# Will this change to a Trainium2 kernel pass its check?

The kernel runs 3 model parts in a row (beit, dsv2, gptneo) on the 8 cores of one Trainium2 chip. It is written with Tile and Bass and kept as a source tree under src/, which a build step joins into one file. The check builds it, runs it in the instruction-level simulator with the race detector on, and compares the outputs with a reference. The source before the change passes.

## The change

~~~diff
--- a/src/beit/attention.py
+++ b/src/beit/attention.py
@@ -1,32 +1,34 @@
 from concourse import mybir
+from src.beit.qkv import values
 from src.common.consts import first_column
 from src.common.order import NUMBER
 from src.common.sems import RING
 from src.common.softmax import attend
 ACT = mybir.ActivationFunctionType
-def run(nc, arena, c, t, s, at, values):
+SCORES = (0, 1, 2, 6)
+def run(nc, arena, c, t, s, at):
     bv = first_column("beit_b_v")
+    own = (slice(0, 64), slice(64, 128))
     for n in (NUMBER["beit.hank0"], NUMBER["beit.hank1"]):
         nc.tensor.wait_ge(s.ring[n % RING], 16 * (n // RING + 1))
-    def scores(n):
-        h, i = n // 4, n % 4
-        own, q = slice(h * 64, h * 64 + 64), slice(i * 128, (i + 1) * 128)
-        lo = 384 - 128 * i
-        nc.tensor.matmul(arena.bank(n % 3), c.flip[:], t.hank[:, h, lo:lo + 512], start=True, stop=False)
-        nc.tensor.matmul(arena.bank(n % 3), t.qT[own, q], t.kT[own, :], start=False, stop=True).then_inc(s.pe, 1)
-    def mix(h):
-        own = slice(h * 64, h * 64 + 64)
+    def scores(tiles):
+        for n in tiles:
+            lo = 384 - 128 * (n // 2)
+            nc.tensor.matmul(arena.bank(SCORES[n % 4]), c.flip[:], t.hank[:, n % 2, lo:lo + 512], start=True, stop=False)
+        for n in tiles:
+            q = slice(n // 2 * 128, n // 2 * 128 + 128)
+            nc.tensor.matmul(arena.bank(SCORES[n % 4]), t.qT[own[n % 2], q], t.kT[own[n % 2], :], start=False, stop=True).then_inc(s.pe, 1)
+    def mix(_):
         for r in range(4):
-            mm = nc.tensor.matmul(arena.banks[4 + h][own, :], t.v[:, r, own], t.pt[:, h, r, :], start=r == 0, stop=r == 3)
+            for h in range(2):
+                mm = nc.tensor.matmul(arena.banks[4][own[h], :], t.v[:, r, own[h]], t.pt[:, h, r, :], start=r == 0, stop=r == 3)
         mm.then_inc(s.pe, 1)
-    def leave(h):
-        own = slice(h * 64, h * 64 + 64)
-        nc.scalar.activation(t.mixT[own, :], arena.banks[4 + h][own, :], ACT.Identity,
-                             bias=c.cols_a[own, bv:bv + 1], scale=1.0).then_inc(s.act, 1)
-    nc.tensor.wait_ge(s.dve, at[2])
+    def leave(_):
+        nc.scalar.activation(t.mixT[:], arena.bank(4), ACT.Identity, bias=c.cols_a[:, bv:bv + 1], scale=1.0).then_inc(s.act, 1)
+    nc.tensor.wait_ge(s.dve, at[2] - 1)
     nc.tensor.wait_ge(s.act, at[1])
-    at, left = attend(nc, arena, c, s, at, [512] * 8, scores, t.p, t.small[:, 8:40], (3, 7),
-                      lambda n: t.pt[:, n // 4, :, n % 4 * 128:n % 4 * 128 + 128], (0, 1, 2, 4, 5, 6), {0: (5, (2, 3)), 1: (8, (6, 7))}, mix, leave, 6,
-                      lambda at: values(nc, arena, t, s, at))
+    at, left = attend(nc, arena, c, s, at, [512] * 8, SCORES, 2, scores, t.p, t.small[:, 8:40], (3, 7),
+                      lambda n: t.pt[:, n % 2, :, n // 2 * 128:n // 2 * 128 + 128], (0, 1, 2, 4, 5, 6), {0: (8, (6, 7))}, mix, leave,
+                      None, lambda n, pe, act: values(nc, arena, t, s, n, pe, act))
     return at
 
--- a/src/beit/qkv.py
+++ b/src/beit/qkv.py
@@ -19,25 +19,30 @@
             mm = nc.tensor.matmul(arena.bank(bank), w[:, k, :], t.hT[:, k, :], start=k == 0, stop=k == 7)
             if k == 7:
                 mm.then_inc(s.pe, 1)
-    for n, group in enumerate("ab"):
-        turn_columns(nc, arena, c, s, group, 7 - n)
-        nc.vector.wait_ge(s.pe, pe + 3 + n)
-        keep_columns(nc, arena, c, s, group, 7 - n)
+    turn_columns(nc, arena, c, s, "a", 7)
+    turn_columns(nc, arena, c, s, "b", 3)
+    nc.vector.wait_ge(s.pe, pe + 3)
+    keep_columns(nc, arena, c, s, "a", 7)
     nc.vector.wait_ge(s.dve, dve + 1)
     nc.vector.tensor_scalar(t.qT[:], arena.bank(4), c.cols_a[:, bq:bq + 1], config.SCALE, ALU.add, ALU.mult).then_inc(s.dve, 1)
+    nc.vector.wait_ge(s.pe, pe + 4)
+    keep_columns(nc, arena, c, s, "b", 3)
     nc.scalar.wait_ge(s.dve, dve + 1)
     nc.scalar.activation(t.kT[:], arena.bank(5), ACT.Identity, bias=c.cols_a[:, bk:bk + 1], scale=1.0).then_inc(s.act, 1)
     return pe + 4, act + 1, dve + 3, pool
-def values(nc, arena, t, s, at):
-    pe, act, dve, pool = at
-    load = NUMBER["beit.wv"]
-    nc.tensor.wait_ge(s.ring[load % RING], 16 * (load // RING + 1))
-    for r in range(4):
-        for k in range(8):
-            mm = nc.tensor.matmul(arena.bank(7)[:, r * 128:(r + 1) * 128], t.hT[:, k, r * 128:(r + 1) * 128], t.wv[:, k, :],
-                                  start=k == 0, stop=k == 7)
+def values(nc, arena, t, s, r, pe, act):
+    if r == 0:
+        load = NUMBER["beit.wv"]
+        nc.tensor.wait_ge(s.ring[load % RING], 16 * (load // RING + 1))
+    if r > 3:
+        return pe, act
+    for k in range(8):
+        mm = nc.tensor.matmul(arena.bank(5)[:, r * 128:(r + 1) * 128], t.hT[:, k, r * 128:(r + 1) * 128], t.wv[:, k, :],
+                              start=k == 0, stop=k == 7)
+    if r < 3:
+        return pe, act
     mm.then_inc(s.pe, 1)
     nc.scalar.wait_ge(s.pe, pe + 1)
-    nc.scalar.copy(t.v[:, :, :], arena.bank(7).rearrange("p (r e) -> p r e", r=4)).then_inc(s.act, 1)
-    return pe + 1, act + 1, dve, pool
+    nc.scalar.copy(t.v[:, :, :], arena.bank(5).rearrange("p (r e) -> p r e", r=4)).then_inc(s.act, 1)
+    return pe + 1, act + 1
 
--- a/src/beit/stages.py
+++ b/src/beit/stages.py
@@ -36,9 +36,9 @@
         consts.load_first(nc, c, s, k.ins)
         consts.load_columns(nc, c, s, k.ins)
         at = norm_in.run(nc, arena, c, t, s)
-        done.update({(s.dve, at[2] + 1): [c.cols_a[:]], (s.dve, at[2] + 2): [c.cols_b[:]]})
+        done.update({(s.dve, at[2] + 1): [c.cols_a[:]], (s.dve, at[2] + 3): [c.cols_b[:]]})
         at = qkv.run(nc, arena, c, t, s, at)
-        at = mix.run(nc, arena, c, t, s, at, qkv.values)
+        at = mix.run(nc, arena, c, t, s, at)
         settle(done, s, at, [t.x, t.h, t.hT, t.stats, t.aggr, t.small, t.wq, t.wk, t.wv, t.qT, t.kT, t.v, t.p, t.pt, t.mixT, t.hank,
                              t.gb, c.eye, c.flip, c.ones, c.first, c.rows_a, c.rows_b, c.eps6, *arena.banks])
 def gains(k):
--- a/src/common/order.py
+++ b/src/common/order.py
@@ -4,9 +4,9 @@
     "dsv2.wkvr2", "dsv2.wkvr3", "dsv2.lift",
     "dsv2.wo",
     "dsv2.wg0",
-    "dsv2.wu0",
+    "dsv2.wu0", "dsv2.wg1",
     "gptneo.k0", "gptneo.k1",
-    "dsv2.wg1", "dsv2.wu1", "dsv2.sg1", "dsv2.su1", "dsv2.wd0", "dsv2.wd1", "dsv2.wd2", "dsv2.wd3",
+    "dsv2.wu1", "dsv2.sg1", "dsv2.su1", "dsv2.wd0", "dsv2.wd1", "dsv2.wd2", "dsv2.wd3",
     "gptneo.wq", "gptneo.wk", "gptneo.wv", "gptneo.v0", "gptneo.v1", "gptneo.bo", "gptneo.wo",
 )
 NUMBER = {name: n for n, name in enumerate(ORDER)}
--- a/src/common/softmax.py
+++ b/src/common/softmax.py
@@ -3,17 +3,21 @@
 ALU = mybir.AluOpType
 ACT = mybir.ActivationFunctionType
 AX = mybir.AxisListType
-def attend(nc, arena, c, s, at, widths, scores, p, m, turned, dst, on_act, after, mix, leave, idle=None, between=None):
+def attend(nc, arena, c, s, at, widths, ring, group, scores, p, m, turned, dst, on_act, after, mix, leave, idle=None, fill=None):
     pe, act, dve, pool = at
-    count = len(widths)
+    count, ahead = len(widths), len(ring) // group
     of_scores, of_exp, evac, left, due = {}, {}, {}, {}, []
-    for n in range(3):
-        scores(n)
-        pe += 1
-        of_scores[n] = pe
+    def form(g):
+        tiles = range(g * group, min((g + 1) * group, count))
+        scores(tiles)
+        for i, n in enumerate(tiles):
+            of_scores[n] = pe + i + 1
+        return len(tiles)
+    for g in range(ahead):
+        pe += form(g)
     for n in range(-1, count + 1):
         if n + 1 < count:
-            sb, pn, k = arena.bank((n + 1) % 3, widths[n + 1]), p[:, (n + 1) % 3, 0:widths[n + 1]], 4 * n + 4
+            sb, pn, k = arena.bank(ring[(n + 1) % len(ring)], widths[n + 1]), p[:, (n + 1) % 3, 0:widths[n + 1]], 4 * n + 4
             nc.vector.wait_ge(s.pe, of_scores[n + 1])
             nc.vector.tensor_reduce(m[:, k:k + 1], sb, AX.X, ALU.max, negate=True).then_inc(s.dve, 1)
             dve += 1
@@ -21,9 +25,6 @@
             nc.scalar.activation(pn, sb, ACT.Exp, bias=m[:, k:k + 1], scale=1.0, accum_out=m[:, k + 1:k + 2]).then_inc(s.act, 1)
             act += 1
             of_exp[n + 1] = act
-        if n == -1 and between:
-            pe, act, dve, pool = between((pe, act, dve, pool))
-            of_values = act
         if 0 <= n < count:
             pn, k, w = p[:, n % 3, 0:widths[n]], 4 * n, widths[n]
             nc.vector.wait_ge(s.act, of_exp[n])
@@ -34,18 +35,16 @@
             nc.tensor.wait_ge(s.dve, dve)
             if n >= 2:
                 nc.tensor.wait_ge(*evac[n - 2])
-            elif between:
-                nc.tensor.wait_ge(s.act, of_values)
             tp = arena.bank16(turned[n % 2])
             for r in range(w // 128):
                 turn = nc.tensor.transpose(tp[:, r * 128:(r + 1) * 128], pn[:, r * 128:(r + 1) * 128], c.eye[:])
             turn.then_inc(s.pe, 1)
             pe += 1
             of_turn = pe
-            if n + 3 < count:
-                scores(n + 3)
-                pe += 1
-                of_scores[n + 3] = pe
+            if (n + 1) % group == 0 and n + 1 + (ahead - 1) * group < count:
+                pe += form((n + 1) // group + ahead - 1)
+            if fill is not None:
+                pe, act = fill(n, pe, act)
             if idle is not None:
                 warm(nc, arena, c, idle, 1)
         for h, ready in due:
--- a/src/dsv2/attention.py
+++ b/src/dsv2/attention.py
@@ -8,7 +8,8 @@
         nc.vector.tensor_scalar(t.residg[:, m, :].rearrange("p (r c) -> p r c", r=6), t.resid[:, 2:8, m, :],
                                 c.cols_b[:, g + m:g + m + 1], None, ALU.mult)
 def run(nc, arena, c, t, s, at):
-    def scores(n):
+    def scores(tiles):
+        n = tiles[0]
         h, i = n // 3, n % 3
         q, out = slice(i * 128, (i + 1) * 128), arena.bank(n % 3, 128 * (i + 1))
         nc.tensor.matmul(out, t.qn[:, h, q], t.kn[:, h, 0:128 * (i + 1)], start=True, stop=False)
@@ -25,7 +26,7 @@
     nc.tensor.wait_ge(s.act, at[1])
     nc.tensor.wait_ge(s.dve, at[2])
     (pe, act, dve, pool), left = attend(
-        nc, arena, c, s, at, [128, 256, 384] * 2, scores, t.p, t.small[:, 4:28], (4, 7),
+        nc, arena, c, s, at, [128, 256, 384] * 2, (0, 1, 2), 1, scores, t.p, t.small[:, 4:28], (4, 7),
         lambda n: t.pt[:, n // 3, 0:n % 3 + 1, n % 3 * 128:n % 3 * 128 + 128], (1, 4), {0: (3, (1, 2)), 1: (6, (4, 5))}, mix, leave)
     return (pe, act, dve, pool), left[0]
 
--- a/src/dsv2/stages.py
+++ b/src/dsv2/stages.py
@@ -15,6 +15,8 @@
         scatter(cc, 2, beit.flat(t.resid), b.y0T[:].rearrange("p d (s k) c -> p (d s) (k c)", k=2))
         done = {}
         with tc.tile_critical(name="dsv2_entry", done=done):
+            nc.sync.wait_ge(s.pe, 2)
+            k.load(done, "dsv2.wu0", "dsv2.wg1")
             warm(nc, arena, c, 6, 4)
             at = latents.norm(nc, arena, c, t, s)
             at = latents.turn(nc, arena, c, t, s, at)
@@ -24,11 +26,8 @@
             settle(done, s, at, [t.wqc, t.latn, t.ktmp, t.krot, t.kcs, t.small, t.hT0, t.hT1, t.qn, t.qr, t.qtab,
                                  c.eye, c.ones, c.cols_b, c.eps6, *arena.banks])
         gather(cc, 3, beit.flat(t.lat), t.lsrc[:].rearrange("p k c -> p (k c)"))
-        beit.rows(k)
         done = {}
         with tc.tile_critical(name="dsv2_mix", done=done):
-            nc.sync.wait_ge(s.pe, 1)
-            k.load(done, "dsv2.wu0", "dsv2.wu0")
             warm(nc, arena, c, 0, 10)
             at = lift.run(nc, arena, c, t, s)
             at, first = mix.run(nc, arena, c, t, s, at)
@@ -37,6 +36,7 @@
                                  c.eye, c.ones, c.mask, c.cols_b, *arena.banks])
         for h, (dst, src) in enumerate(((t.mix0, t.mixs0), (t.mix1, t.mixs1))):
             gather(cc, 4 + h, dst[:], src[:])
+        beit.rows(k)
 def experts(k):
     nc, tc, arena, c, s, t = k.nc, k.tc, k.arena, k.c, k.s, k.d
     with tc.collective(replica_groups=EVERY, shared_outs=[x[:] for x in (t.xg0, t.xg1, t.ssall, t.x2all)], sems=4) as cc:
@@ -58,7 +58,7 @@
     done = {}
     with tc.tile_critical(name="dsv2_up", done=done):
         nc.sync.wait_ge(s.pe, 1)
-        k.load(done, "dsv2.wg1", "gptneo.wo")
+        k.load(done, "dsv2.wu1", "gptneo.wo")
         warm(nc, arena, c, 7, 3)
         at = hidden.up(nc, arena, c, t, s)
         settle(done, s, at, [t.xg0, t.xg1, t.wg, t.wu, t.ssall, t.rst, t.rstg, t.gates, t.t1, t.t2, t.sil, t.hid, c.ones, c.eye, c.ones32,
~~~

## Review

The diff issues the two column turns in src/beit/qkv.py back to back, on banks 7 and 3, renumbers the DVE counts, and makes values() write bank 5. The question for this look is which banks, counts and waits src/beit/qkv.py uses before the change.

~~~text
$ cat -n src/beit/qkv.py | sed -n '1,50p'
1	from concourse import mybir
2	from src.beit import config
3	from src.beit.norm_in import ON_ACT
4	from src.common.consts import first_column, keep_columns, turn_columns
5	from src.common.order import NUMBER
6	from src.common.sems import RING
7	ALU = mybir.AluOpType
8	ACT = mybir.ActivationFunctionType
9	def run(nc, arena, c, t, s, at):
10	    pe, act, dve, pool = at
11	    bq, bk = first_column("beit_b_q"), first_column("beit_b_k")
12	    for n in (NUMBER["beit.wq"], NUMBER["beit.wk"]):
13	        nc.tensor.wait_ge(s.ring[n % RING], 16 * (n // RING + 1))
14	    for k in range(8):
15	        on_act = sum(j in ON_ACT for j in range(k + 1))
16	        nc.tensor.wait_ge(s.act, act - 4 + on_act)
17	        nc.tensor.wait_ge(s.dve, dve - 4 + k + 1 - on_act)
18	        for bank, w in ((4, t.wq), (5, t.wk)):
19	            mm = nc.tensor.matmul(arena.bank(bank), w[:, k, :], t.hT[:, k, :], start=k == 0, stop=k == 7)
20	            if k == 7:
21	                mm.then_inc(s.pe, 1)
22	    for n, group in enumerate("ab"):
23	        turn_columns(nc, arena, c, s, group, 7 - n)
24	        nc.vector.wait_ge(s.pe, pe + 3 + n)
25	        keep_columns(nc, arena, c, s, group, 7 - n)
26	    nc.vector.wait_ge(s.dve, dve + 1)
27	    nc.vector.tensor_scalar(t.qT[:], arena.bank(4), c.cols_a[:, bq:bq + 1], config.SCALE, ALU.add, ALU.mult).then_inc(s.dve, 1)
28	    nc.scalar.wait_ge(s.dve, dve + 1)
29	    nc.scalar.activation(t.kT[:], arena.bank(5), ACT.Identity, bias=c.cols_a[:, bk:bk + 1], scale=1.0).then_inc(s.act, 1)
30	    return pe + 4, act + 1, dve + 3, pool
31	def values(nc, arena, t, s, at):
32	    pe, act, dve, pool = at
33	    load = NUMBER["beit.wv"]
34	    nc.tensor.wait_ge(s.ring[load % RING], 16 * (load // RING + 1))
35	    for r in range(4):
36	        for k in range(8):
37	            mm = nc.tensor.matmul(arena.bank(7)[:, r * 128:(r + 1) * 128], t.hT[:, k, r * 128:(r + 1) * 128], t.wv[:, k, :],
38	                                  start=k == 0, stop=k == 7)
39	    mm.then_inc(s.pe, 1)
40	    nc.scalar.wait_ge(s.pe, pe + 1)
41	    nc.scalar.copy(t.v[:, :, :], arena.bank(7).rearrange("p (r e) -> p r e", r=4)).then_inc(s.act, 1)
42	    return pe + 1, act + 1, dve, pool
~~~

Lines 18 to 30 show that q and k fill banks 4 and 5, turns use banks 7 and 6, and qT is written after keep_columns for both groups. The changed lines call turn_columns and keep_columns in another order. The question for this look is what these helpers, imported at line 4, read, write, wait on and increment.

~~~text
$ cat -n src/common/consts.py | sed -n '1,75p'
1	from concourse import mybir
2	from src.common.arena import BF16, F32, P
3	ALU = mybir.AluOpType
4	MASKED = -(2.0 ** 100)
5	TABLE = {
6	    "const.eye": ("const", 0, [P, P], BF16),
7	    "const.flip": ("const", 256, [P, P], BF16),
8	    "const.ones": ("const", 512, [P, P], BF16),
9	    "const.mask": ("const", 768, [P, P], BF16),
10	    "const.eye32": ("const", 1024, [P, P], F32),
11	    "const.ones32": ("const", 1536, [P, P], F32),
12	    "const.halves": ("const", 10240, [P, P], F32),
13	    "const.rows_a": ("const", 2048, [P, P], BF16),
14	    "const.rows_b": ("const", 2304, [P, P], BF16),
15	    "const.cols_a": ("const", 2560, [P, 64], F32),
16	    "const.cols_b": ("const", 2816, [P, 64], F32),
17	    "const.first": ("const", 3136, [P, 2, 8], BF16),
18	    "const.eps6": ("const", 3072, [P, 1], F32),
19	    "const.eps5": ("const", 3104, [P, 1], F32),
20	}
21	COLUMNS = {
22	    "a": [("beit_b_q", 1), ("beit_b_k", 1), ("beit_b_v", 1), ("beit_g_m", 8),
23	          ("beit_b_m", 8), ("beit_b_up", 4), ("beit_b_down", 8), ("beit_ls_m", 8)],
24	    "b": [("dsv2_g_a", 16), ("dsv2_g_c", 4), ("dsv2_g_m", 2), ("gptneo_g_a", 16), ("gptneo_b_a", 16)],
25	}
26	def first_column(name):
27	    for group in COLUMNS.values():
28	        at = 0
29	        for key, n in group:
30	            if key == name:
31	                return at
32	            at += n
33	    raise KeyError(name)
34	def build(nc, c):
35	    g = nc.gpsimd
36	    g.memset(c.ones[:], 1.0)
37	    g.memset(c.ones32[:], 1.0)
38	    g.affine_select(c.eye[:], c.ones[:], [[-1, P]], ALU.is_equal, 0.0, base=0, channel_multiplier=1)
39	    g.affine_select(c.flip[:], c.ones[:], [[1, P]], ALU.is_equal, 0.0, base=1 - P, channel_multiplier=1)
40	    g.affine_select(c.eye32[:], c.ones32[:], [[-1, P]], ALU.is_equal, 0.0, base=0, channel_multiplier=1)
41	    g.memset(c.halves[:], 0.0)
42	    for at in (-64, 0, 64):
43	        g.affine_select(c.halves[:], c.halves[:], [[-1, P]], ALU.not_equal, 0.5, base=at, channel_multiplier=1)
44	    g.memset(c.eps6[:], 1e-6)
45	    g.memset(c.eps5[:], 1e-5)
46	    g.memset(c.mask[:], 0.0)
47	    g.affine_select(c.mask[:], c.mask[:], [[-1, P]], ALU.is_ge, MASKED, base=0, channel_multiplier=1)
48	def load_columns(nc, c, s, ins):
49	    for group, rows, sem in (("a", c.rows_a, s.cols_a), ("b", c.rows_b, s.cols_b)):
50	        at = 0
51	        for key, n in COLUMNS[group]:
52	            nc.scalar.dma_start(rows[at:at + n, :], ins[key][:].rearrange("(k p) -> k p", p=P)).then_inc(sem, 16)
53	            at += n
54	def load_first(nc, c, s, ins):
55	    for n, key in enumerate(("beit_g_a", "beit_b_a")):
56	        nc.scalar.dma_start(c.first[:, n, :], ins[key][:].rearrange("(p k) -> p k", k=8)).then_inc(s.first, 16)
57	def turn_columns(nc, arena, c, s, group, bank):
58	    n = sum(n for _, n in COLUMNS[group])
59	    rows, sem = (c.rows_a, s.cols_a) if group == "a" else (c.rows_b, s.cols_b)
60	    nc.tensor.wait_ge(sem, 16 * len(COLUMNS[group]))
61	    nc.tensor.transpose(arena.bank16(bank)[:, 0:n], rows[0:n, :], c.eye[0:n, 0:n]).then_inc(s.pe, 1)
62	def keep_columns(nc, arena, c, s, group, bank):
63	    n = sum(n for _, n in COLUMNS[group])
64	    cols = c.cols_a if group == "a" else c.cols_b
65	    nc.vector.tensor_copy(cols[:, 0:n], arena.bank16(bank)[:, 0:n]).then_inc(s.dve, 1)
~~~

The qkv lines left open what the shared loop does with these counts. The diff rebuilds attend in src/common/softmax.py. The question for this look is which waits, banks and due lists the loop has beyond the hunks, and when the mix and leave steps are called.

~~~text
$ cat -n src/common/softmax.py | sed -n '1,80p'
1	from concourse import mybir
2	from src.common.warm import warm
3	ALU = mybir.AluOpType
4	ACT = mybir.ActivationFunctionType
5	AX = mybir.AxisListType
6	def attend(nc, arena, c, s, at, widths, scores, p, m, turned, dst, on_act, after, mix, leave, idle=None, between=None):
7	    pe, act, dve, pool = at
8	    count = len(widths)
9	    of_scores, of_exp, evac, left, due = {}, {}, {}, {}, []
10	    for n in range(3):
11	        scores(n)
12	        pe += 1
13	        of_scores[n] = pe
14	    for n in range(-1, count + 1):
15	        if n + 1 < count:
16	            sb, pn, k = arena.bank((n + 1) % 3, widths[n + 1]), p[:, (n + 1) % 3, 0:widths[n + 1]], 4 * n + 4
17	            nc.vector.wait_ge(s.pe, of_scores[n + 1])
18	            nc.vector.tensor_reduce(m[:, k:k + 1], sb, AX.X, ALU.max, negate=True).then_inc(s.dve, 1)
19	            dve += 1
20	            nc.scalar.wait_ge(s.dve, dve)
21	            nc.scalar.activation(pn, sb, ACT.Exp, bias=m[:, k:k + 1], scale=1.0, accum_out=m[:, k + 1:k + 2]).then_inc(s.act, 1)
22	            act += 1
23	            of_exp[n + 1] = act
24	        if n == -1 and between:
25	            pe, act, dve, pool = between((pe, act, dve, pool))
26	            of_values = act
27	        if 0 <= n < count:
28	            pn, k, w = p[:, n % 3, 0:widths[n]], 4 * n, widths[n]
29	            nc.vector.wait_ge(s.act, of_exp[n])
30	            nc.vector.reciprocal(m[:, k + 2:k + 3], m[:, k + 1:k + 2]).then_inc(s.dve, 1)
31	            nc.vector.wait_ge(s.dve, dve + 1)
32	            nc.vector.tensor_scalar(pn, pn, m[:, k + 2:k + 3], None, ALU.mult).then_inc(s.dve, 1)
33	            dve += 2
34	            nc.tensor.wait_ge(s.dve, dve)
35	            if n >= 2:
36	                nc.tensor.wait_ge(*evac[n - 2])
37	            elif between:
38	                nc.tensor.wait_ge(s.act, of_values)
39	            tp = arena.bank16(turned[n % 2])
40	            for r in range(w // 128):
41	                turn = nc.tensor.transpose(tp[:, r * 128:(r + 1) * 128], pn[:, r * 128:(r + 1) * 128], c.eye[:])
42	            turn.then_inc(s.pe, 1)
43	            pe += 1
44	            of_turn = pe
45	            if n + 3 < count:
46	                scores(n + 3)
47	                pe += 1
48	                of_scores[n + 3] = pe
49	            if idle is not None:
50	                warm(nc, arena, c, idle, 1)
51	        for h, ready in due:
52	            nc.scalar.wait_ge(s.pe, ready)
53	            leave(h)
54	            act += 1
55	            left[h] = act
56	        due = []
57	        if n >= 1:
58	            w = widths[n - 1]
59	            src = arena.bank16(turned[(n - 1) % 2])[:, 0:w].rearrange("p (r t) -> p r t", t=128)
60	            if n - 1 in on_act:
61	                nc.scalar.wait_ge(s.pe, before_turn)
62	                nc.scalar.copy(dst(n - 1), src).then_inc(s.act, 1)
63	                act += 1
64	                evac[n - 1] = (s.act, act)
65	            else:
66	                nc.vector.wait_ge(s.pe, before_turn)
67	                nc.vector.tensor_copy(dst(n - 1), src).then_inc(s.dve, 1)
68	                dve += 1
69	                evac[n - 1] = (s.dve, dve)
70	        if n >= 0:
71	            before_turn = of_turn
72	        for h, (last, tiles) in after.items():
73	            if n == last:
74	                for i in tiles:
75	                    nc.tensor.wait_ge(*evac[i])
76	                mix(h)
77	                pe += 1
78	                due.append((h, pe))
79	    for h, ready in due:
80	        nc.scalar.wait_ge(s.pe, ready)
~~~

keep_columns at consts.py:65 increments s.dve once and turn_columns at 61 increments s.pe once. softmax.py:14-78 shows the loop and its waits. The dsv2 hunk moves the wu0 load into dsv2_entry together with wg1. What does dsv2/stages.py hold around those loads, and which waits precede them?

~~~text
$ cat -n src/dsv2/stages.py | sed -n '1,80p'
1	from contextlib import contextmanager
2	from src.beit import stages as beit
3	from src.common.exchange import EVERY, gather, scatter
4	from src.common.sems import settle
5	from src.common.warm import warm
6	from src.dsv2 import attention as mix
7	from src.dsv2 import config, down as out_sums, experts as hidden, finish as total, latents, lift, out_proj, query, weights
8	from src.gptneo import stages as gptneo
9	def attention(k):
10	    nc, tc, arena, c, s, t, b = k.nc, k.tc, k.arena, k.c, k.s, k.d, k.b
11	    land = [t.hT0, t.hT1, t.resid, t.lat, t.mix0, t.mix1]
12	    with tc.collective(replica_groups=EVERY, shared_outs=[x[:] for x in land], sems=6) as cc:
13	        for n, (dst, src) in enumerate(((t.hT0, b.h00), (t.hT1, b.h01))):
14	            gather(cc, n, beit.flat(dst), src[:].rearrange("p k c -> p (k c)"))
15	        scatter(cc, 2, beit.flat(t.resid), b.y0T[:].rearrange("p d (s k) c -> p (d s) (k c)", k=2))
16	        done = {}
17	        with tc.tile_critical(name="dsv2_entry", done=done):
18	            warm(nc, arena, c, 6, 4)
19	            at = latents.norm(nc, arena, c, t, s)
20	            at = latents.turn(nc, arena, c, t, s, at)
21	            done[(s.dve, at[2])] = [t.lsrc[:]]
22	            query.first_half(nc, arena, t)
23	            at = query.second_half(nc, arena, t, s, at)
24	            settle(done, s, at, [t.wqc, t.latn, t.ktmp, t.krot, t.kcs, t.small, t.hT0, t.hT1, t.qn, t.qr, t.qtab,
25	                                 c.eye, c.ones, c.cols_b, c.eps6, *arena.banks])
26	        gather(cc, 3, beit.flat(t.lat), t.lsrc[:].rearrange("p k c -> p (k c)"))
27	        beit.rows(k)
28	        done = {}
29	        with tc.tile_critical(name="dsv2_mix", done=done):
30	            nc.sync.wait_ge(s.pe, 1)
31	            k.load(done, "dsv2.wu0", "dsv2.wu0")
32	            warm(nc, arena, c, 0, 10)
33	            at = lift.run(nc, arena, c, t, s)
34	            at, first = mix.run(nc, arena, c, t, s, at)
35	            done[(s.act, first)] = [t.mixs0[:]]
36	            settle(done, s, at, [t.lat, t.latv, t.lift, t.kn, t.v, t.qn, t.qr, t.p, t.pt, t.small, t.mixs1, t.resid, t.residg,
37	                                 c.eye, c.ones, c.mask, c.cols_b, *arena.banks])
38	        for h, (dst, src) in enumerate(((t.mix0, t.mixs0), (t.mix1, t.mixs1))):
39	            gather(cc, 4 + h, dst[:], src[:])
40	def experts(k):
41	    nc, tc, arena, c, s, t = k.nc, k.tc, k.arena, k.c, k.s, k.d
42	    with tc.collective(replica_groups=EVERY, shared_outs=[x[:] for x in (t.xg0, t.xg1, t.ssall, t.x2all)], sems=4) as cc:
43	        done = {}
44	        with tc.tile_critical(name="dsv2_out", done=done):
45	            nc.sync.wait_ge(s.pe, 1)
46	            k.load(done, "gptneo.k0", "gptneo.k1")
47	            warm(nc, arena, c, 3, 16)
48	            at = out_proj.run(nc, arena, c, t, s)
49	            done.update({(s.dve, 1): [t.xgs0[:]], (s.dve, 4): [t.xgs1[:]], (s.dve, 5): [t.x2T[:]]})
50	            settle(done, s, at, [t.wo, t.mix0, t.mix1, t.resid, t.residg, t.x2T, t.sq, t.ssrow, c.ones, c.eye, c.cols_b,
51	                                 *[arena.banks[i] for i in (0, 1, 2, 3)]])
52	        gather(cc, 0, t.xg0[:], t.xgs0[:])
53	        gather(cc, 1, t.xg1[:], t.xgs1[:])
54	        gather(cc, 2, t.ssall[:], t.ssrow[:], "R p c -> S (R p) c")
55	        gather(cc, 3, t.x2all[:], t.x2T[:, :, 368:384], "R p m c -> S p R m c")
56	    gptneo.keys(k, 0)
57	    gptneo.keys(k, 1)
58	    done = {}
59	    with tc.tile_critical(name="dsv2_up", done=done):
60	        nc.sync.wait_ge(s.pe, 1)
61	        k.load(done, "dsv2.wg1", "gptneo.wo")
62	        warm(nc, arena, c, 7, 3)
63	        at = hidden.up(nc, arena, c, t, s)
64	        settle(done, s, at, [t.xg0, t.xg1, t.wg, t.wu, t.ssall, t.rst, t.rstg, t.gates, t.t1, t.t2, t.sil, t.hid, c.ones, c.eye, c.ones32,
65	                             c.eps6, *[arena.banks[i] for i in (0, 1, 2, 3, 4, 7)]])
66	@contextmanager
67	def sums(k):
68	    t, g = k.d, k.g
69	    land = [t.yall0, t.yall1, t.y16all, t.y1all0, t.y1all1, g.mixall, g.oall]
70	    with k.tc.collective(replica_groups=EVERY, shared_outs=[x[:] for x in land] + [k.rows0[:, :]], sems=8) as cc:
71	        yield cc
72	def last_tokens(k, cc):
73	    nc, arena, s, t = k.nc, k.arena, k.s, k.d
74	    done = {}
75	    with k.tc.tile_critical(name="dsv2_last", done=done):
76	        out_sums.last_tokens(nc, arena, t, s)
77	        warm(nc, arena, k.c, 6, 2)
78	        at = out_sums.turn_last(nc, arena, k.c, t, s)
79	        settle(done, s, at, [t.hid, t.wd, t.y16r, t.y16s, k.c.eye, k.c.ones, *[arena.banks[i] for i in (4, 5, 6)]])
80	    gather(cc, 0, t.y16all[:], t.y16s[:].rearrange("p k t -> p (k t)"))
~~~

Lines 16 to 25 hold the norm, turn and query work of dsv2_entry; line 31 loads wu0 only in dsv2_mix, and line 61 loads wg1 in dsv2_up. The changed load brings both forward. Where are wu and wg placed, who reads them, and where is load defined?

~~~text
$ grep -rnE 'def load|dsv2\.w[ug]|NUMBER\[|t\.w[ug]\b|RING\b|"w[ug]"|def rows|attend\(' src
src/gptneo/stages.py:58:def rows_out(k):
src/gptneo/attention.py:3:from src.common.sems import RING
src/gptneo/attention.py:45:    for load in (NUMBER["gptneo.v0"], NUMBER["gptneo.v1"]):
src/gptneo/attention.py:46:        nc.tensor.wait_ge(s.ring[load % RING], 16 * (load // RING + 1))
src/gptneo/weights.py:2:from src.common.sems import RING
src/gptneo/weights.py:5:    load = NUMBER[f"gptneo.k{h}"]
src/gptneo/weights.py:6:    nc.tensor.wait_ge(s.ring[load % RING], 16 * (load // RING + 1))
src/gptneo/out_proj.py:4:from src.common.sems import RING
src/gptneo/out_proj.py:11:    load = NUMBER["gptneo.wo"]
src/gptneo/out_proj.py:12:    nc.tensor.wait_ge(s.ring[load % RING], 16 * (load // RING + 1))
src/gptneo/out_proj.py:18:    load = NUMBER["gptneo.bo"]
src/gptneo/out_proj.py:19:    nc.vector.wait_ge(s.ring[load % RING], 16 * (load // RING + 1))
src/gptneo/loads.py:3:def loads(t, ins):
src/gptneo/qkv.py:3:from src.common.sems import RING
src/gptneo/qkv.py:9:        load = NUMBER["gptneo." + name]
src/gptneo/qkv.py:10:        nc.tensor.wait_ge(s.ring[load % RING], 16 * (load // RING + 1))
src/schedule.py:24:    def load(self, done, first, last):
src/common/stream.py:2:from src.common.sems import RING
src/common/stream.py:4:    for i, n in enumerate(range(NUMBER[first], NUMBER[last] + 1)):
src/common/stream.py:6:        if n >= RING:
src/common/stream.py:7:            nc.sync.wait_ge(s.ring[n % RING], 16 * (n // RING))
src/common/stream.py:8:        nc.sync.dma_start(dst, src).then_inc(s.ring[n % RING], 16)
src/common/order.py:6:    "dsv2.wg0",
src/common/order.py:7:    "dsv2.wu0",
src/common/order.py:9:    "dsv2.wg1", "dsv2.wu1", "dsv2.sg1", "dsv2.su1", "dsv2.wd0", "dsv2.wd1", "dsv2.wd2", "dsv2.wd3",
src/common/consts.py:48:def load_columns(nc, c, s, ins):
src/common/consts.py:54:def load_first(nc, c, s, ins):
src/common/sems.py:1:RING = 24
src/common/sems.py:8:        self.ring = [tc.alloc_semaphore(f"ring{i}") for i in range(RING)]
src/common/softmax.py:6:def attend(nc, arena, c, s, at, widths, scores, p, m, turned, dst, on_act, after, mix, leave, idle=None, between=None):
src/beit/stages.py:89:            k.load(done, "dsv2.wg0", "dsv2.wg0")
src/beit/stages.py:94:def rows(k):
src/beit/norm_in.py:3:from src.common.sems import RING
src/beit/norm_in.py:10:    load, var, rstd = NUMBER[f"beit.x{i}"], t.aggr[:, i, 1:2], t.small[:, i:i + 1]
src/beit/norm_in.py:11:    nc.vector.wait_ge(s.ring[load % RING], 16 * (load // RING + 1))
src/beit/mlp.py:5:from src.common.sems import RING
src/beit/mlp.py:10:    load = NUMBER["beit.wup"]
src/beit/mlp.py:11:    nc.tensor.wait_ge(s.ring[load % RING], 16 * (load // RING + 1))
src/beit/mlp.py:27:    load = NUMBER["beit.wdn"]
src/beit/mlp.py:28:    nc.tensor.wait_ge(s.ring[load % RING], 16 * (load // RING + 1))
(84 lines in all)
~~~

stream.py:4-8 issues the slice in ORDER, with a sync wait on ring n % RING for n of 24 or more; the placements did not fit in the list. Which table lines place wu, wg and the other dsv2 tiles, at which offsets, and which lines in src/dsv2 use wg and wu?

~~~text
$ grep -rnE '^ +"[a-z0-9_.]+": \(|w[gu]\b|"dsv2\.w[gu]' src/dsv2
src/dsv2/stages.py:31:            k.load(done, "dsv2.wu0", "dsv2.wu0")
src/dsv2/stages.py:61:        k.load(done, "dsv2.wg1", "gptneo.wo")
src/dsv2/stages.py:64:        settle(done, s, at, [t.xg0, t.xg1, t.wg, t.wu, t.ssall, t.rst, t.rstg, t.gates, t.t1, t.t2, t.sil, t.hid, c.ones, c.eye, c.ones32,
src/dsv2/experts.py:31:        one(nc, arena, t, s, t.wg, "g", b, j, n).then_inc(s.pe, 1)
src/dsv2/experts.py:34:        one(nc, arena, t, s, t.wu, "u", 2 + b, j, n).then_inc(s.pe, 1)
src/dsv2/plan.py:3:    "dsv2.wqr": ("raw", 0, [128, 16, 384], BF16),
src/dsv2/plan.py:4:    "dsv2.wkvr": ("raw", 12288, [128, 16, 576], BF16),
src/dsv2/plan.py:5:    "dsv2.wqc": ("attn", 0, [128, 8, 512], BF16),
src/dsv2/plan.py:6:    "dsv2.lift": ("attn", 17408, [128, 4, 512], BF16),
src/dsv2/plan.py:7:    "dsv2.wo": ("attn", 21504, [128, 16, 256], BF16),
src/dsv2/plan.py:8:    "dsv2.wg": ("gate", 0, [128, 16, 880], BF16),
src/dsv2/plan.py:9:    "dsv2.wu": ("up", 0, [128, 16, 880], BF16),
src/dsv2/plan.py:10:    "dsv2.wd": ("down", 0, [128, 7, 2048], BF16),
src/dsv2/plan.py:11:    "dsv2.diag": ("act", 2048, [128, 16, 128], BF16),
src/dsv2/plan.py:12:    "dsv2.qtab": ("const", 3200, [128, 384], F32),
src/dsv2/plan.py:13:    "dsv2.cs": ("const", 4736, [128, 3, 128], BF16),
src/dsv2/plan.py:14:    "dsv2.kcs": ("const", 5504, [64, 128], BF16),
src/dsv2/plan.py:15:    "dsv2.gates": ("const", 5760, [128, 2, 384], BF16),
src/dsv2/plan.py:16:    "dsv2.lsrc": ("const", 7296, [128, 5, 64], BF16),
src/dsv2/plan.py:17:    "dsv2.latn": ("const", 7936, [64, 512], BF16),
src/dsv2/plan.py:18:    "dsv2.krot": ("const", 8960, [64, 2, 64], BF16),
src/dsv2/plan.py:19:    "dsv2.ktmp": ("const", 9216, [64, 2, 64], F32),
src/dsv2/plan.py:20:    "dsv2.small": ("const", 9728, [128, 64], F32),
src/dsv2/plan.py:23:    "dsv2.lat": ("early", 8192, [128, 8, 5, 64], BF16),
src/dsv2/plan.py:24:    "dsv2.mix0": ("early", 13312, [128, 8, 384], BF16),
src/dsv2/plan.py:25:    "dsv2.mix1": ("early", 19456, [128, 8, 384], BF16),
src/dsv2/plan.py:26:    "dsv2.resid": ("early", 25600, [128, 8, 2, 64], BF16),
src/dsv2/plan.py:27:    "dsv2.qn": ("early", 27648, [128, 2, 384], BF16),
src/dsv2/plan.py:28:    "dsv2.qr": ("early", 29184, [128, 2, 384], BF16),
src/dsv2/plan.py:29:    "dsv2.kn": ("early", 30720, [128, 2, 384], BF16),
src/dsv2/plan.py:30:    "dsv2.v": ("early", 32256, [128, 3, 256], BF16),
src/dsv2/plan.py:31:    "dsv2.pt": ("early", 33792, [128, 2, 3, 384], BF16),
src/dsv2/plan.py:32:    "dsv2.p": ("early", 38400, [128, 3, 384], BF16),
src/dsv2/plan.py:33:    "dsv2.latv": ("act", 2048, [128, 4, 384], BF16),
src/dsv2/plan.py:34:    "dsv2.mixs0": ("act", 5120, [128, 384], BF16),
src/dsv2/plan.py:35:    "dsv2.mixs1": ("act", 5888, [128, 384], BF16),
src/dsv2/plan.py:37:    "dsv2.residg": ("act", 6656, [128, 2, 384], BF16),
src/dsv2/plan.py:38:    "dsv2.xgs0": ("act", 8192, [128, 384], BF16),
src/dsv2/plan.py:39:    "dsv2.xgs1": ("act", 8960, [128, 384], BF16),
src/dsv2/plan.py:40:    "dsv2.sq": ("act", 9728, [128, 2, 384], BF16),
(65 lines in all)
~~~

plan.py:8-9 puts wg in region gate and wu in region up, both 28160 bytes per partition; experts.py:31 and 34 read them. Wherever those regions are shared, an earlier load could overwrite live data. Which other tiles lie in gate and up, and where are regions based?

~~~text
$ grep -rnE '\("(gate|up)",|"(gate|up|raw|attn|early|down)": *[0-9\(]|REGIONS|"beit\.[a-z0-9]+": \(' src
src/gptneo/plan.py:10:    "gptneo.oall": ("gate", 16384, [16, 8, 256], BF16),
src/gptneo/plan.py:11:    "gptneo.mixall": ("gate", 20480, [128, 8, 32], BF16),
src/gptneo/plan.py:12:    "gptneo.xT": ("up", 20480, [128, 16, 16], BF16),
src/gptneo/plan.py:13:    "gptneo.cen": ("up", 20992, [128, 16, 16], F32),
src/gptneo/plan.py:14:    "gptneo.sq": ("up", 22016, [128, 16, 16], F32),
src/gptneo/plan.py:15:    "gptneo.hT": ("up", 23040, [128, 16, 16], BF16),
src/gptneo/plan.py:16:    "gptneo.sums": ("up", 23552, [128, 4, 16], F32),
src/gptneo/plan.py:17:    "gptneo.qf": ("up", 23808, [128, 32], F32),
src/gptneo/plan.py:18:    "gptneo.qb": ("up", 23936, [128, 32], BF16),
src/gptneo/plan.py:19:    "gptneo.vn": ("up", 24000, [128, 32], F32),
src/gptneo/plan.py:20:    "gptneo.prod": ("up", 24128, [128, 32], F32),
src/gptneo/plan.py:21:    "gptneo.sT": ("up", 24256, [128, 32], F32),
src/gptneo/plan.py:22:    "gptneo.pT": ("up", 24384, [128, 32], BF16),
src/gptneo/plan.py:23:    "gptneo.mix": ("up", 24448, [128, 32], BF16),
src/gptneo/plan.py:24:    "gptneo.small": ("up", 24512, [32, 16], F32),
src/gptneo/plan.py:25:    "gptneo.diag": ("up", 24576, [32, 32], F32),
src/gptneo/plan.py:26:    "gptneo.p": ("up", 24704, [32, 128], BF16),
src/gptneo/plan.py:27:    "gptneo.o": ("up", 24960, [16, 256], BF16),
src/gptneo/plan.py:28:    "gptneo.xr": ("up", 25472, [128, 2, 16], BF16),
src/common/arena.py:5:REGIONS = {
src/common/arena.py:7:    "gate": (10752, 28160),
src/common/arena.py:8:    "up": (38912, 28160),
src/common/arena.py:9:    "down": (67072, 28672),
src/common/arena.py:10:    "attn": (95744, 29696),
src/common/arena.py:11:    "raw": (125440, 30720),
src/common/arena.py:12:    "early": (156160, 42496),
src/common/arena.py:15:assert all(a + n <= END - BASE for a, n in REGIONS.values())
src/common/arena.py:23:        first, room = REGIONS[region]
src/beit/plan.py:3:    "beit.wq": ("early", 0, [128, 8, 128], BF16),
src/beit/plan.py:4:    "beit.wk": ("early", 2048, [128, 8, 128], BF16),
src/beit/plan.py:5:    "beit.wv": ("early", 4096, [128, 8, 128], BF16),
src/beit/plan.py:6:    "beit.wo": ("early", 6144, [128, 8, 1024], BF16),
src/beit/plan.py:7:    "beit.wup": ("early", 22528, [128, 8, 512], BF16),
src/beit/plan.py:8:    "beit.wdn": ("early", 30720, [128, 4, 1024], BF16),
src/beit/plan.py:9:    "beit.hank": ("early", 38912, [128, 2, 896], BF16),
src/beit/plan.py:10:    "beit.x": ("down", 0, [128, 4, 1024], BF16),
src/beit/plan.py:11:    "beit.h": ("down", 8192, [128, 4, 1024], BF16),
src/beit/plan.py:15:    "beit.v": ("down", 26624, [128, 4, 128], BF16),
src/beit/plan.py:17:    "beit.pt": ("down", 8192, [128, 2, 4, 512], BF16),
src/beit/plan.py:18:    "beit.p": ("gate", 0, [128, 3, 512], BF16),
(84 lines in all)
~~~

arena.py:7-8 ends gate exactly where up begins. beit/plan.py:17 puts pt at down 8192, the bytes of h, and line 18 puts p in gate. The changed values() reads hT until tile 3, after pt is partly written. Which bytes do hT, v, qT, kT, mixT and the tiles in gate or up occupy?

~~~text
$ cat -n src/beit/plan.py | sed -n '1,60p'
1	from src.common.arena import BF16, F32
2	TABLE = {
3	    "beit.wq": ("early", 0, [128, 8, 128], BF16),
4	    "beit.wk": ("early", 2048, [128, 8, 128], BF16),
5	    "beit.wv": ("early", 4096, [128, 8, 128], BF16),
6	    "beit.wo": ("early", 6144, [128, 8, 1024], BF16),
7	    "beit.wup": ("early", 22528, [128, 8, 512], BF16),
8	    "beit.wdn": ("early", 30720, [128, 4, 1024], BF16),
9	    "beit.hank": ("early", 38912, [128, 2, 896], BF16),
10	    "beit.x": ("down", 0, [128, 4, 1024], BF16),
11	    "beit.h": ("down", 8192, [128, 4, 1024], BF16),
12	    "beit.hT": ("down", 16384, [128, 8, 512], BF16),
13	    "beit.qT": ("down", 24576, [128, 512], BF16),
14	    "beit.kT": ("down", 25600, [128, 512], BF16),
15	    "beit.v": ("down", 26624, [128, 4, 128], BF16),
16	    "beit.mixT": ("down", 27648, [128, 512], BF16),
17	    "beit.pt": ("down", 8192, [128, 2, 4, 512], BF16),
18	    "beit.p": ("gate", 0, [128, 3, 512], BF16),
19	    "beit.x1": ("down", 16384, [128, 512], F32),
20	    "beit.hn": ("down", 18432, [128, 512], BF16),
21	    "beit.bob": ("up", 0, [128, 512], BF16),
22	    "beit.xown": ("up", 1024, [128, 512], BF16),
23	    "beit.lsa": ("up", 2048, [128, 512], BF16),
24	    "beit.xres": ("up", 3072, [128, 512], F32),
25	    "beit.hs0": ("act", 8192, [128, 4, 64], BF16),
26	    "beit.hs1": ("act", 8704, [128, 4, 64], BF16),
27	    "beit.x1bT": ("act", 9216, [128, 8, 64], F32),
28	    "beit.hall0": ("up", 10240, [128, 8, 4, 64], BF16),
29	    "beit.hall1": ("up", 14336, [128, 8, 4, 64], BF16),
30	    "beit.yall0": ("up", 18432, [128, 8, 2, 64], BF16),
31	    "beit.yall1": ("up", 20480, [128, 8, 2, 64], BF16),
32	    "beit.yall2": ("up", 22528, [128, 8, 2, 64], BF16),
33	    "beit.yall3": ("up", 24576, [128, 8, 2, 64], BF16),
34	    "beit.mixr": ("up", 26624, [128, 8, 64], BF16),
35	    "beit.ysrc0": ("down", 8192, [128, 8, 2, 64], BF16),
36	    "beit.ysrc1": ("down", 10240, [128, 8, 2, 64], BF16),
37	    "beit.ysrc2": ("down", 12288, [128, 8, 2, 64], BF16),
38	    "beit.ysrc3": ("down", 14336, [128, 8, 2, 64], BF16),
39	    "beit.hid": ("down", 24576, [128, 4, 512], BF16),
40	    "beit.y0T": ("act", 11264, [128, 2, 8, 64], BF16),
41	    "beit.h00": ("act", 8192, [128, 4, 64], BF16),
42	    "beit.h01": ("act", 8704, [128, 4, 64], BF16),
43	    "beit.y0": ("raw", 27648, [64, 1024], BF16),
44	    "beit.sq": ("act", 6656, [128, 8, 64], BF16),
45	    "beit.y0g": ("act", 4096, [128, 2, 8, 64], BF16),
46	    "beit.rinv": ("act", 7680, [128, 64], F32),
47	    "beit.stats": ("act", 13312, [128, 4, 2, 6], F32),
48	    "beit.aggr": ("act", 13504, [128, 4, 2], F32),
49	    "beit.small": ("act", 13568, [128, 64], F32),
50	    "beit.gb": ("act", 13856, [128, 2, 8], F32),
51	    "beit.bls": ("act", 13824, [128, 8], F32),
52	}
~~~

hT lies at down 16384 to 24576, v at 26624, and pt ends at 16384, so the later values() reads untouched bytes. In up, the yall tiles lie at 18432 to 26624, inside wu. The diff moves beit.rows behind the wu0 load. What does rows at beit/stages.py:94 read?

~~~text
$ cat -n src/beit/stages.py | sed -n '28,105p'
28	    with k.tc.tile_critical(name="beit_res", done=done):
29	        at = out_proj.residual(k.nc, c, t, s)
30	        settle(done, s, at, [t.xres, t.bob, t.lsa, t.xown, t.bls, c.cols_a])
31	def attention(k):
32	    nc, tc, arena, c, s, t = k.nc, k.tc, k.arena, k.c, k.s, k.b
33	    done = {}
34	    with tc.tile_critical(name="beit_in", done=done):
35	        warm(nc, arena, c, 5, 12)
36	        consts.load_first(nc, c, s, k.ins)
37	        consts.load_columns(nc, c, s, k.ins)
38	        at = norm_in.run(nc, arena, c, t, s)
39	        done.update({(s.dve, at[2] + 1): [c.cols_a[:]], (s.dve, at[2] + 2): [c.cols_b[:]]})
40	        at = qkv.run(nc, arena, c, t, s, at)
41	        at = mix.run(nc, arena, c, t, s, at, qkv.values)
42	        settle(done, s, at, [t.x, t.h, t.hT, t.stats, t.aggr, t.small, t.wq, t.wk, t.wv, t.qT, t.kT, t.v, t.p, t.pt, t.mixT, t.hank,
43	                             t.gb, c.eye, c.flip, c.ones, c.first, c.rows_a, c.rows_b, c.eps6, *arena.banks])
44	def gains(k):
45	    done = {}
46	    with k.tc.tile_critical(name="dsv2_diag", done=done):
47	        at = weights.diagonals(k.nc, k.c, k.d, k.s)
48	        settle(done, k.s, at, [k.d.diag, k.c.eye, k.c.cols_b])
49	def feed_forward(k):
50	    nc, tc, arena, c, s, t = k.nc, k.tc, k.arena, k.c, k.s, k.b
51	    land = [t.mixr, t.hall0, t.hall1, t.yall0, t.yall1, t.yall2, t.yall3]
52	    with tc.collective(replica_groups=EVERY, shared_outs=[x[:] for x in land], sems=7) as cc:
53	        scatter(cc, 0, t.mixr[:], t.mixT[:], "R p (S c) -> S p R c")
54	        dsv2.fold_query(k)
55	        residual(k)
56	        done = {}
57	        with tc.tile_critical(name="beit_out", done=done):
58	            nc.sync.wait_ge(s.pe, 1)
59	            k.load(done, "dsv2.wkvr2", "dsv2.lift")
60	            warm(nc, arena, c, 4, 8)
61	            at = out_proj.project(nc, arena, t, s)
62	            warm(nc, arena, c, 4, 8)
63	            at = out_proj.norm(nc, arena, c, t, s, at)
64	            done[(s.act, at[1])] = [t.hs0[:]]
65	            done[(s.dve, at[2])] = [t.hs1[:]]
66	            at = out_proj.turn_residual(nc, arena, c, t, s, at)
67	            settle(done, s, at, [t.mixr, t.wo, t.lsa, t.xres, t.x1, t.stats, t.aggr, t.small, t.hn, t.x1bT, t.bls, c.eye, c.eye32, c.halves, c.ones,
68	                                 c.cols_a, c.eps6, *[arena.banks[i] for i in (0, 2, 3, 4, 5, 7)]])
69	        for p in range(2):
70	            gather(cc, 1 + p, flat((t.hall0, t.hall1)[p]), (t.hs0, t.hs1)[p][:].rearrange("p k c -> p (k c)"))
71	        dsv2.tables(k)
72	        done = {}
73	        with tc.tile_critical(name="beit_mlp", done=done):
74	            nc.sync.wait_ge(s.pe, 1)
75	            k.load(done, "dsv2.wo", "dsv2.wo")
76	            warm(nc, arena, c, 6, 12)
77	            at = mlp.up(nc, arena, c, t, s)
78	            done[(s.pe, at[0])] = [t.wup[:], t.hall0[:], t.hall1[:]]
79	            at = mlp.down(nc, arena, t, s, at)
80	            for p, y in enumerate((t.ysrc0, t.ysrc1, t.ysrc2, t.ysrc3)):
81	                done.setdefault((s.act, at[1] - 6 + 2 * p), []).append(y[:])
82	            settle(done, s, at, [t.wdn, t.hid, c.cols_a, c.ones, c.eye, *arena.banks])
83	        for p in range(4):
84	            scatter(cc, 3 + p, flat((t.yall0, t.yall1, t.yall2, t.yall3)[p]), flat((t.ysrc0, t.ysrc1, t.ysrc2, t.ysrc3)[p]))
85	        done = {}
86	        with tc.tile_critical(name="beit_end", done=done):
87	            nc.scalar.preload_act_table_set("natural_log_exp_and_others")
88	            nc.sync.wait_ge(s.pe, 2)
89	            k.load(done, "dsv2.wg0", "dsv2.wg0")
90	            at = finish.run(nc, arena, c, t, k.d, s)
91	            done.update({(s.dve, at[2] - 1): [t.h00[:]], (s.dve, at[2]): [t.h01[:]]})
92	            settle(done, s, at, [t.yall0, t.yall1, t.yall2, t.yall3, t.y0T, t.y0g, t.x1bT, t.sq, t.rinv, k.d.wkvr, k.d.small,
93	                                 c.eye, c.ones, c.cols_a, c.cols_b, c.eps6, *arena.banks])
94	def rows(k):
95	    t, s, done = k.b, k.s, {}
96	    with k.tc.tile_critical(name="beit_rows", done=done):
97	        at = finish.natural(k.nc, k.arena, k.c, t, s)
98	        settle(done, s, at, [t.y0T, t.y0, k.c.eye, k.arena.banks[3]])
99	def output(k, cc, n):
100	    nc, t = k.nc, k.b
101	    gather(cc, n, k.rows0[:, :], t.y0[:], "R p c -> S (R p) c")
102	    nc.sync.dma_start(k.outs[0][:, :], k.rows0[:, :])
~~~

Lines 94 to 98 show that rows touches y0T, y0 and bank 3, not yall; yall is read in beit_end, before dsv2_entry. Whether the wu0 and wg1 writes are ordered after that depends on Tile's dependencies. What does the load at src/schedule.py:24 do, and in which order do the stages and gptneo steps run?

~~~text
$ cat -n src/schedule.py | sed -n '1,75p'
1	from src.beit import stages as beit
2	from src.common import consts, stream
3	from src.common.arena import BF16, Arena, Names
4	from src.common.sems import Sems
5	from src.dsv2 import stages as dsv2
6	from src.dsv2 import loads as dsv2_loads
7	from src.dsv2 import plan as dsv2_plan
8	from src.beit import loads as beit_loads
9	from src.beit import plan as beit_plan
10	from src.gptneo import loads as gptneo_loads
11	from src.gptneo import plan as gptneo_plan
12	from src.gptneo import stages as gptneo
13	class Kernel:
14	    def __init__(self, tc, ins, outs):
15	        self.tc, self.nc, self.ins, self.outs = tc, tc.nc, ins, outs
16	        self.arena = Arena(tc.nc)
17	        self.c = Names(self.arena, consts.TABLE)
18	        self.s = Sems(tc)
19	        self.b = Names(self.arena, beit_plan.TABLE)
20	        self.d = Names(self.arena, dsv2_plan.TABLE)
21	        self.g = Names(self.arena, gptneo_plan.TABLE)
22	        self.rows0 = tc.nc.dram_tensor("y0_rows", [512, 1024], BF16)
23	        self.loads = beit_loads.loads(self.b, ins) | dsv2_loads.loads(self.d, ins) | gptneo_loads.loads(self.g, ins)
24	    def load(self, done, first, last):
25	        stream.issue(self.nc, self.s, self.loads, done, first, last)
26	def run(tc, ins, outs):
27	    k = Kernel(tc, ins, outs)
28	    beit.start(k)
29	    beit.attention(k)
30	    beit.gains(k)
31	    beit.feed_forward(k)
32	    dsv2.attention(k)
33	    dsv2.experts(k)
34	    with dsv2.sums(k) as cc:
35	        dsv2.last_tokens(k, cc)
36	        beit.output(k, cc, 7)
37	        dsv2.down(k, 0, range(3))
38	        gptneo.arrived(k)
39	        dsv2.down(k, 0, range(3, 5))
40	        gptneo.centred(k)
41	        dsv2.down(k, 0, range(5, 7))
42	        gptneo.scaled(k)
43	        dsv2.down(k, 0, range(7, 8))
44	        dsv2.spread(k, cc, 0)
45	        gptneo.projections(k)
46	        dsv2.down(k, 1, range(3))
47	        gptneo.probabilities(k)
48	        dsv2.down(k, 1, range(3, 6))
49	        gptneo.attention(k, cc)
50	        dsv2.add_up(k, 0)
51	        dsv2.down(k, 1, range(6, 8))
52	        dsv2.spread(k, cc, 1)
53	        dsv2.finish(k, cc, 0)
54	        gptneo.output(k, cc)
55	        dsv2.add_up(k, 1)
56	        dsv2.finish(k, cc, 1)
57	        gptneo.rows_out(k)
~~~

schedule.py:28-33 runs beit.feed_forward before dsv2.attention, and line 25 hands loads to stream.issue; these lines do not show how Tile orders them. Do any dsv2 tiles besides wg and wu lie in gate or up, and how many s.pe increments does dsv2_entry make for the new sync wait of 2?

~~~text
$ grep -rnE '\("(gate|up)"|def (norm|turn|first_half|second_half)|then_inc\(s\.pe|f"dsv2|"dsv2.wg0|t\.w[gu]\[' src/dsv2
src/dsv2/stages.py:84:    with k.tc.tile_critical(name=f"dsv2_down{p}", done=done):
src/dsv2/stages.py:96:    with k.tc.tile_critical(name=f"dsv2_sum{p}", done=done):
src/dsv2/stages.py:103:    with k.tc.tile_critical(name=f"dsv2_rows{p}", done=done):
src/dsv2/down.py:12:    mm.then_inc(s.pe, 1)
src/dsv2/down.py:15:def turn_last(nc, arena, c, t, s):
src/dsv2/down.py:20:    turn.then_inc(s.pe, 1)
src/dsv2/down.py:35:        mm.then_inc(s.pe, 1)
src/dsv2/experts.py:18:    nc.tensor.matmul(ss, c.ones32[0:8, :], t.ssall[:], start=True, stop=True).then_inc(s.pe, 1)
src/dsv2/experts.py:31:        one(nc, arena, t, s, t.wg, "g", b, j, n).then_inc(s.pe, 1)
src/dsv2/experts.py:34:        one(nc, arena, t, s, t.wu, "u", 2 + b, j, n).then_inc(s.pe, 1)
src/dsv2/query.py:5:def first_half(nc, arena, t):
src/dsv2/query.py:9:def second_half(nc, arena, t, s, at):
src/dsv2/query.py:15:        mm.then_inc(s.pe, 1)
src/dsv2/latents.py:9:        load = NUMBER[f"dsv2.wkvr{part}"]
src/dsv2/latents.py:20:def norm(nc, arena, c, t, s):
src/dsv2/latents.py:41:def turn(nc, arena, c, t, s, at):
src/dsv2/latents.py:48:    nc.tensor.transpose(tp[:, 256:320], t.krot[:, :, :].rearrange("p d c -> p (d c)"), c.eye[0:64, 0:64]).then_inc(s.pe, 1)
src/dsv2/plan.py:8:    "dsv2.wg": ("gate", 0, [128, 16, 880], BF16),
src/dsv2/plan.py:9:    "dsv2.wu": ("up", 0, [128, 16, 880], BF16),
src/dsv2/plan.py:54:    "dsv2.yall0": ("gate", 0, [128, 8, 512], BF16),
src/dsv2/plan.py:55:    "dsv2.yall1": ("gate", 8192, [128, 8, 256], BF16),
src/dsv2/plan.py:56:    "dsv2.y16all": ("gate", 12288, [128, 8, 256], BF16),
src/dsv2/plan.py:57:    "dsv2.y1all0": ("up", 0, [128, 2, 8, 256], BF16),
src/dsv2/plan.py:58:    "dsv2.y1all1": ("up", 8192, [128, 1, 8, 256], BF16),
src/dsv2/plan.py:59:    "dsv2.y16r": ("gate", 20992, [128, 512], BF16),
src/dsv2/plan.py:60:    "dsv2.y16s": ("gate", 22016, [128, 16, 16], BF16),
src/dsv2/plan.py:61:    "dsv2.y1T0": ("gate", 25088, [128, 2, 256], BF16),
src/dsv2/plan.py:62:    "dsv2.y1T1": ("gate", 26112, [128, 2, 128], BF16),
src/dsv2/plan.py:63:    "dsv2.y1n0": ("gate", 26624, [128, 2, 256], BF16),
src/dsv2/plan.py:64:    "dsv2.y1n1": ("gate", 27648, [128, 1, 256], BF16),
src/dsv2/lift.py:14:        mm.then_inc(s.pe, 1)
src/dsv2/lift.py:25:        mm.then_inc(s.pe, 1)
src/dsv2/finish.py:9:    mm.then_inc(s.pe, 1)
src/dsv2/finish.py:13:def turn(nc, arena, c, t, s, p):
src/dsv2/finish.py:18:    mm.then_inc(s.pe, 1)
src/dsv2/attention.py:16:        nc.tensor.matmul(out, t.qr[:, h, q], t.lat[:, 2:4 + 2 * i, 4, :], start=False, stop=True).then_inc(s.pe, 1)
src/dsv2/attention.py:22:        mm.then_inc(s.pe, 1)
src/dsv2/weights.py:21:        nc.tensor.matmul(out, t.diag[:, 8 + k, :], t.wqr[:, 8 + k, :], start=False, stop=True).then_inc(s.pe, 1)
src/dsv2/weights.py:45:    turn.then_inc(s.pe, 1)
src/dsv2/out_proj.py:17:                mm.then_inc(s.pe, 1)
(46 lines in all)
~~~

plan.py:54-64 are the other gate and up tiles in src/dsv2, from the later sums stage by name; latents.py:48 increments s.pe once and query.py:15 in addition, likely in a loop. The mix step now interleaves two accumulations in bank 4, partitions 0 to 63 and 64 to 127. What do the docs state about start flags and groups sharing a bank?

~~~text
$ grep -rnE 'start ?= ?(True|False)|`start`|accumulation group|zero region|pending|accumulat.*(bank|PSUM|partition)|(bank|PSUM).*accumulat' docs
(library or docs, not printed)
~~~

02-psum.md lines 13, 14, 156 and 166 state that start=True clears the has_written bits, not the data, of the bank on just those 32-partition quadrants that the matmul writes, and that accumulations sharing a bank are independent where they lie on different 32-partition quadrants, so the two halves of bank 4 do not disturb each other. Left open are Tile's own ordering of the earlier loads and the exact s.pe total of dsv2_entry. Does the changed kernel pass the check?

## Verdict

1. The change alternates heads in pairs of score tiles on banks 0, 1, 2, 6, spreads values() over tiles 0 to 3 in bank 5, mixes both heads in bank 4, and loads wu0 and wg1 in dsv2_entry.
2. Columns: group a takes dve+1, qT dve+2, group b dve+3. The at[2]-1 wait covers qT; the transpose of tile 0 into bank 3 waits for a later DVE count, after keep_columns.
3. Probabilities: tile 3 is now scored before tile 0 is turned, so softmax.py:17 no longer protects slot 0 of p. The waits at lines 61 and 66, in front of the copies of turned tiles, do: exp(n+1) follows the copy of n-2 on ACT, or for tile 3 on DVE before reduce(6).
4. Banks: tiles 4 and 5 are scored after the exponentials of tiles 0 and 1, tiles 6 and 7 after those of tiles 2 and 3. Bank 5 follows kT through at[1]. hT (down 16384 to 24576) misses pt, which ends at 16384.
5. Bank 4, the heaviest risk: interleaved starts write partitions 0 to 63 and 64 to 127, and by 02-psum.md:14 a start clears by quadrant, so sums survive.
6. Loads: order stays contiguous and waits use NUMBER. The up tiles of beit end in beit_end; rows touches y0T, y0 and bank 3. latents.py:48 plus query.py:15 likely give at least two increments. Tile's ordering and this total remain open, weighed as small.
7. Likely outcome: passes.

Forecast: passes.

## The check

~~~text
tile_stack_beit_dsv2_gptneo.py: 44 modules, 1669 lines
Relative error of output 0 in the simulator: 3.509e-03
Relative error of output 1 in the simulator: 5.953e-03
Relative error of output 2 in the simulator: 6.323e-03
1 passed
~~~

## What the pass rests on

The changed kernel passed, with relative errors between 3.509e-03 and 6.323e-03. The diff lowers the wait of PE in beit/attention.py to at[2] - 1, exactly the count of qT. Does lowering it by one more expose the read of qT?

In the changed beit/qkv.py DVE raises s.dve to dve+1 with keep_columns for group a, to dve+2 with qT and to dve+3 with keep_columns for group b, and run returns dve+3. The wait at[2] - 1 in beit/attention.py therefore names dve+2, the write of qT. With at[2] - 2 PE waits just for cols_a; the wait on s.act at[1] covers kT, whose own wait is also dve+1. Nothing then orders the first score matmuls, which read qT, after the DVE write of qT.

~~~diff
--- a/src/beit/attention.py
+++ b/src/beit/attention.py
@@ -25,7 +25,7 @@
         mm.then_inc(s.pe, 1)
     def leave(_):
         nc.scalar.activation(t.mixT[:], arena.bank(4), ACT.Identity, bias=c.cols_a[:, bv:bv + 1], scale=1.0).then_inc(s.act, 1)
-    nc.tensor.wait_ge(s.dve, at[2] - 1)
+    nc.tensor.wait_ge(s.dve, at[2] - 2)
     nc.tensor.wait_ge(s.act, at[1])
     at, left = attend(nc, arena, c, s, at, [512] * 8, SCORES, 2, scores, t.p, t.small[:, 8:40], (3, 7),
                       lambda n: t.pt[:, n % 2, :, n // 2 * 128:n // 2 * 128 + 128], (0, 1, 2, 4, 5, 6), {0: (8, (6, 7))}, mix, leave,
~~~

The race detector should stop the run with a data race (RaceCondition) between the DVE write of qT and a score matmul on PE that reads qT in the beit_in block.

~~~text
tile_stack_beit_dsv2_gptneo.py: 44 modules, 1669 lines
E   concourse.bass_interp.WorkerRaceCondition: Worker process crashed during simulation: 1 (exit code 1), 2 (exit code 1), 3 (exit code 1), 4 (exit code 1), 5 (exit code 1), 6 (exit code 1), 7 (exit code 1), 8 (exit code 1)
E   Worker 1 raised bass_rust.RaceCondition: Single-core race (core 0)
E   READ(timed_kernel/beit.qT_118) without proper synchronization with prior op WRITE(timed_kernel/beit.qT_118) which is DVE instruction #23, but this READ is only synchronized with DVE instructions through #22.
E   Prior Instruction I-525 : DVE TensorScalarPtr wait:S[dve]>=18 out=[dt.bfloat16@timed_kernel/beit.qT_118_set:[[512, 128], [1, 512]]] in=[dt.float32@bank4_set:[[512, 128], [1, 512]], dt.float32@timed_kernel/const.cols_a_103_set:[[64, 128], [1, 1]], 0.125] op0=AluOpType.add reverse0=False op1=AluOpType.mult reverse1=False apply_transpose=False is_tensor_scalar_addr=False is_scalar_tensor_tensor=False is_tensor_tensor_scan=False negate_second_output=False  update:S[dve]++1 layer=timed_kernel
E   Current Instruction I-536 :  PE Matmult out=[dt.float32@bank0_set:[[512, 128], [1, 512]]] in=[dt.bfloat16@timed_kernel/beit.kT_119_set:[[512, 64], [1, 512]], dt.bfloat16@timed_kernel/beit.qT_118_set:[[512, 64], [1, 128]]] start_tensor_calc=False stop_tensor_calc=True tile_size=(64, 128) tile_position=(0, 0)  update:S[pe]++1 layer=timed_kernel
E   Prior WRITE AP: PhysicalAccessPattern(ap=[[512, 128], [1, 512]], offset=0, dtype=dt.bfloat16, dynamic_ap_info=None, memref='timed_kernel/beit.qT_118', memsetref='timed_kernel/beit.qT_118_set', shape_register=None, bass_ap=None)
E   Current READ AP: PhysicalAccessPattern(ap=[[512, 64], [1, 128]], offset=0, dtype=dt.bfloat16, dynamic_ap_info=None, memref='timed_kernel/beit.qT_118', memsetref='timed_kernel/beit.qT_118_set', shape_register=None, bass_ap=None)
E   Shadow view of prior WRITE:219
E   Shadow view of current READ:232
E   Prior Instruction Traceback:
E     File "test_sim_stack_beit_dsv2_gptneo.py", line 1161, in test_tile_stack_beit_dsv2_gptneo
E       _rtest()
E     File "test_sim_stack_beit_dsv2_gptneo.py", line 867, in test_tile_stack_beit_dsv2_gptneo
E       _ret = tile_stack_beit_dsv2_gptneo_kernel(tc, ins, outs)
E     File "src/main.py:6, in tile_stack_beit_dsv2_gptneo_kernel
E       schedule__run(tc, ins, outs)
E     File "src/schedule.py:29, in schedule__run
E       beit_stages__attention(k)
E     File "src/beit/stages.py:40, in beit_stages__attention
E       at = beit_qkv__run(nc, arena, c, t, s, at)
E     File "src/beit/qkv.py:27, in beit_qkv__run
E       nc.vector.tensor_scalar(t.qT[:], arena.bank(4), c.cols_a[:, bq:bq + 1], beit_config__SCALE, beit_qkv__ALU.add, beit_qkv__ALU.mult).then_inc(s.dve, 1)
E   Current Instruction Traceback:
E     File "test_sim_stack_beit_dsv2_gptneo.py", line 1161, in test_tile_stack_beit_dsv2_gptneo
E       _rtest()
E     File "test_sim_stack_beit_dsv2_gptneo.py", line 867, in test_tile_stack_beit_dsv2_gptneo
E       _ret = tile_stack_beit_dsv2_gptneo_kernel(tc, ins, outs)
E     File "src/main.py:6, in tile_stack_beit_dsv2_gptneo_kernel
E       schedule__run(tc, ins, outs)
E     File "src/schedule.py:29, in schedule__run
E       beit_stages__attention(k)
E     File "src/beit/stages.py:41, in beit_stages__attention
E       at = beit_attention__run(nc, arena, c, t, s, at)
E     File "src/beit/attention.py:30, in beit_attention__run
E       at, left = common_softmax__attend(nc, arena, c, s, at, [512] * 8, beit_attention__SCORES, 2, scores, t.p, t.small[:, 8:40], (3, 7),
E     File "src/common/softmax.py:17, in common_softmax__attend
E       pe += form(g)
E     File "src/common/softmax.py:12, in form
E       scores(tiles)
E     File "src/beit/attention.py:20, in scores
E       nc.tensor.matmul(arena.bank(beit_attention__SCORES[n % 4]), t.qT[own[n % 2], q], t.kT[own[n % 2], :], start=False, stop=True).then_inc(s.pe, 1)
E   caused by RuntimeError: in instruction I-536: OpDebugInfo(OpDebugInfoData { op_name: None, tensorizer_id: None, filename: Some("tile_stack_beit_dsv2_gptneo.py"), lineno: Some(358), bass_funcname: Some("beit_attention__run.<locals>.scores"), kernel_name: Some("test_tile_stack_beit_dsv2_gptneo:timed_kernel"), 
E   (The other workers' errors are in this exception's `raised`, and on stderr.)
1 failed
~~~

## Why

In the changed src/beit/qkv.py, DVE writes qT between the two keep_columns copies, so s.dve reaches dve+2 with qT and dve+3 with the copy for group b. run returns dve+3, so the wait at[2] - 1 in src/beit/attention.py names the count of qT; with it the kernel passed. With at[2] - 2, RaceCondition reported a PE matmul in scores reading qT, synchronized with DVE only through instruction #22, while the write of qT was #23. The runs isolate that wait alone; the interleaved sums in bank 4, the slots of p and the earlier loads of wu0 and wg1 were not tested singly. In these runs the score matmuls held when PE's wait on s.dve reached the count of the qT write, and failed when it stopped one short.

Read before the verdict: src/beit/qkv.py:1-50, src/common/consts.py:1-75, src/common/softmax.py:1-80, src/dsv2/stages.py:1-80, src/beit/plan.py:1-60, src/beit/stages.py:28-105, src/schedule.py:1-75.
